# Will this change to a Trainium2 kernel pass its check?

The kernel runs 3 model parts in a row (persimmon, moonl, qwen317) on the 8 cores of one Trainium2 chip. It is written with Tile and Bass and kept as a source tree under src/, which a build step joins into one file. The check builds it, runs it in the instruction-level simulator with the race detector on, and compares the outputs with a reference. The source before the change passes.

## The change

~~~diff
--- a/src/common/places.py
+++ b/src/common/places.py
@@ -44,14 +44,15 @@
     "m_qT": (2, A + 10), "m_rot": (1.5, A + 12), "m_t1": (3, A + 13.5), "m_t2": (3, W + 121.5), "m_rotT": (1, W + 124.5),
     "m_qL": (5.75, A + 32), "m_p": (1.25, A + 56, A + 57.25, A + 58.5), "m_pT": (2, A + 18, A + 20), "m_mixL": (5.75, A + 24),
     "m_mixT": (2, A + 30), "m_one": (1 / 32, *(A + 55 + i / 32 for i in range(16))), "m_sq": (1, A + 38),
-    "m_x3": (6, A + 32), "m_h3": (2, A), "m_sqT": (2, A + 2), "m_x3_hi": (2, A + 4), "m_x3_lo": (2, A + 6), "m_root": (0.5, A + 8), "m_h3_all": (7.5, W + 88.5, W + 91, W + 96),
+    "m_x3": (6, A + 32), "m_h3": (2, A), "m_sqT": (2, A + 2), "m_x3_hi": (2, A + 4), "m_x3_lo": (2, A + 6), "m_root": (0.5, A + 8), "m_h3_all": (3.75, *(W + 88.5 + 3.75 * b for b in range(4))), "m_root_all": (2.5, W + 103.5),
+    "m_root_halves": (0.3125, A + 9.03125), "m_root_col": (1 / 32, A + 15.25),
     "m_hid": (5, A + 44), "m_hid_last": (0.125, A + 15), "m_th": (1.25, A + 10, A + 11.25), "m_gate": (1.25, A + 12.5, A + 13.75),
     "m_part": (3, W + 103.5, W + 88.5, A + 55, A + 58, W + 91.5), "m_arrived": (3, A, A + 3, A + 6, A + 16, A + 19), "m_y1": (3, W + 116),
 }
 QWEN = {
     "k_past": (4, A + 10, W + 106.5, W + 84, W + 110.5), "v_past": (16, W),
     "q_kT": (8, W + 16, A + 24), "q_w_qkv": (16, W + 60), "q_w_o": (8, W + 76),
-    "q_x_own": (0.75, A + 9.25), "q_mine": (1 / 32, A + 9), "q_xT_own": (0.375, W + 119), "q_xT": _const(4000, 3072), "q_yT": (0.375, W + 119.5),
+    "q_x_own": (0.75, A + 9.25), "q_mine": (1 / 32, A + 9), "q_over": (0.0625, A + 15.3125, A + 15.375), "q_eps_rows": (0.5, A + 13.9375), "q_eps": (1 / 32, A + 15.28125), "q_xT_own": (0.375, W + 119), "q_xT": _const(4000, 3072), "q_yT": (0.375, W + 119.5),
     "q_sqT": (3, W + 121), "q_h": (1, W + 31), "q_halves": (1, W + 32), "q_part": (1, W + 35), "q_arrived": (4, A + 39), "q_y2": (1, W + 44), "q_one": (0.125, W + 45),
     "q_qk": (1, W + 45.125), "q_u": (1, W + 46.125), "q_t": (1, W + 28), "q_sq2": (1, W + 29), "q_qkv": (0.75, W + 30),
     "q_qm": (1, A + 10), "q_p": (1, A + 11), "q_pT": (1, A + 12), "q_dot": (0.5, A + 13), "q_fresh": (0.0625, A + 13.5),
--- a/src/moonl/down.py
+++ b/src/moonl/down.py
@@ -42,6 +42,6 @@
     def add():
         for a, y in enumerate(ys):
             cols = slice(512 * a, 512 * a + 512)
-            ctx.nc.vector.tensor_tensor(plan.y[lo:hi, cols], y[lo:hi, :], plan.x3[lo:hi, cols], ALU.add)
+            ctx.nc.vector.scalar_tensor_tensor(plan.y[lo:hi, cols], y[lo:hi, :], plan.root_col[lo:hi, :], plan.x3[lo:hi, cols], ALU.mult, ALU.add)
     return add
 
--- a/src/moonl/oproj.py
+++ b/src/moonl/oproj.py
@@ -1,8 +1,7 @@
 from src.common import norms
-from src.common.exchange import gather_chunks
-from src.common.types import ACT, ALU, BF, ENGINES, F32, P
+from src.common.exchange import Exchange
+from src.common.types import ACT, ALU, BF, CORES, ENGINES, F32, P
 from src.moonl import config as c
-CHUNKS = (2, 4, 6)
 STEP = 3
 def blocks(ctx, plan, b):
     nc, n, y = ctx.nc, c.MY_TOKENS, ctx.mem.bank("m_x3T", [P, STEP, c.MY_TOKENS], F32, 4 + b)
@@ -17,33 +16,35 @@
     nc, n, count = ctx.nc, c.MY_TOKENS, c.KT // STEP
     own, sq = ctx.tile("m_h3", [P, c.KT, n], BF), ctx.tile("m_sqT", [P, c.KT, n], BF)
     plan.x3_hi, plan.x3_lo = ctx.tile("m_x3_hi", [P, c.KT, n], BF), ctx.tile("m_x3_lo", [P, c.KT, n], BF)
-    total, root = ctx.mem.bank("m_ss", [P, n], F32, 1), ctx.tile("m_root", [P, n], F32)
-    gain = lambda m: ctx.const.col("moonl_g_m", m)
+    total, plan.root = ctx.mem.bank("m_ss", [P, n], F32, 1), ctx.tile("m_root", [P, n], F32)
+    chunks = [ctx.tile("m_h3_all", [P, CORES, STEP * n], BF) for _ in range(count)]
+    plan.root_all = ctx.tile("m_root_all", [P, CORES, n], F32)
     def add_squares(b):
         for m in range(STEP * b, STEP * b + STEP):
             nc.tensor.matmul(total[:], ctx.const.ones[:], sq[:, m, :], start=m == 0, stop=m == c.KT - 1)
-    def halve(b, y):
-        part = slice(STEP * b, STEP * b + STEP)
-        nc.vector.tensor_copy(plan.x3_hi[:, part, :], y[:])
-        nc.vector.tensor_tensor(plan.x3_lo[:, part, :], y[:], plan.x3_hi[:, part, :], ALU.subtract)
-    with ctx.tc.manual_schedule(engines=ENGINES):
-        for b in range(count):
-            y = blocks(ctx, plan, b)
-            nc.scalar.activation(sq[:, STEP * b : STEP * b + STEP, :], y[:], ACT.Square)
+    with Exchange(ctx, [tile[:] for tile in [*chunks, plan.root_all]], "m_norm") as ex, ctx.tc.manual_schedule(engines=ENGINES):
+        for b, chunk in enumerate(chunks):
+            y, part = blocks(ctx, plan, b), slice(STEP * b, STEP * b + STEP)
+            for a in range(STEP):
+                nc.scalar.mul(own[:, STEP * b + a, :], y[:, a, :], ctx.const.col("moonl_g_m", STEP * b + a))
+            nc.scalar.activation(sq[:, part, :], y[:], ACT.Square)
+            ex.gather(chunk[:], own[:, part, :].rearrange("p k t -> p (k t)"))
             if b:
                 add_squares(b - 1)
-            if b < count - 1:
-                for a in range(STEP):
-                    nc.scalar.mul(own[:, STEP * b + a, :], y[:, a, :], gain(STEP * b + a))
-                halve(b, y)
+            nc.vector.tensor_copy(plan.x3_hi[:, part, :], y[:])
+            nc.vector.tensor_tensor(plan.x3_lo[:, part, :], y[:], plan.x3_hi[:, part, :], ALU.subtract)
         add_squares(count - 1)
-        norms.inverse_root(ctx, root[:], total[:], c.EPS, 1.0 / c.WIDTH)
-        for lo, hi in ((0, 2), (2, 6), (6, c.KT - STEP)):
-            nc.vector.tensor_tensor(own[:, lo:hi, :], own[:, lo:hi, :], root[:].unsqueeze(1).broadcast_to([P, hi - lo, n]), ALU.mult)
-        for a in range(STEP):
-            nc.vector.scalar_tensor_tensor(own[:, c.KT - STEP + a, :], y[:, a, :], gain(c.KT - STEP + a), root[:], ALU.mult, ALU.mult)
-        halve(count - 1, y)
-        plan.hg, plan.hg_arrived = gather_chunks(ctx, "m_norm", "m_h3_all", own[:].rearrange("p k t -> p (k t)"), n, CHUNKS)
+        norms.inverse_root(ctx, plan.root[:], total[:], c.EPS, 1.0 / c.WIDTH)
+        plan.hg = [(STEP * b, STEP * b + STEP, chunk) for b, chunk in enumerate(chunks)]
+        plan.hg_arrived = ex.gather(plan.root_all[:], plan.root[:])
+def root_column(ctx, plan):
+    nc, n, turned = ctx.nc, c.MY_TOKENS, ctx.mem.bank("m_root", [c.MY_TOKENS, 1], F32, 1)
+    halves, plan.root_col = ctx.tile("m_root_halves", [1, 2, n], BF), ctx.tile("m_root_col", [n, 1], F32)
+    nc.vector.tensor_copy(halves[:, 0, :], plan.root[0:1, :])
+    nc.vector.tensor_tensor(halves[:, 1, :], plan.root[0:1, :], halves[:, 0, :], ALU.subtract)
+    for k in range(2):
+        nc.tensor.matmul(turned[:], halves[:, k, :], ctx.const.ones[0:1, 0:1], start=k == 0, stop=k == 1)
+    nc.vector.tensor_copy(plan.root_col[:], turned[:])
 class Residual:
     def __init__(self, ctx, plan):
         self.ctx, self.plan, n = ctx, plan, c.MY_TOKENS
--- a/src/moonl/up.py
+++ b/src/moonl/up.py
@@ -32,16 +32,17 @@
                 if residual and lo == 0:
                     residual = residual.add(s)
         s.finish([plan.w_gu, *(h for _, _, h in plan.hg)], "full")
-        s.finish([plan.hid, *banks, *ths, *gates], "dve")
+        s.finish([plan.hid, plan.root_all, *banks, *ths, *gates], "dve")
         s.finish([plan.hid_last], "last")
 def _finish(ctx, plan, s, m, half, part, y, full, ths, gates):
     nc, pair = ctx.nc, s.count["dve"]
     th, gate = ths[pair % SLOTS], gates[pair % SLOTS]
     if part == 0:
-        s.wait("act", "full", full)
+        s.wait("dve", "full", full)
+        s.wait("act", "mid", s.add("mid", nc.vector.tensor_tensor(gate[:], y[:], plan.root_all[:, 4 * half : 4 * half + 4, :], ALU.mult)))
         s.wait("act", "dve", pair - SLOTS + 1)
-        s.wait("dve", "act", s.add("act", nc.scalar.activation(th[:], y[:], ACT.Tanh, scale=0.5)))
-        s.add("mid", nc.vector.scalar_tensor_tensor(gate[:], th[:], 1.0, y[:], ALU.add, ALU.mult))
+        s.wait("dve", "act", s.add("act", nc.scalar.activation(th[:], gate[:], ACT.Tanh, scale=0.5)))
+        s.add("mid", nc.vector.scalar_tensor_tensor(gate[:], th[:], 1.0, gate[:], ALU.add, ALU.mult))
         return
     out = plan.hid[:, m, :, 4 * half : 4 * half + 4, :].rearrange("p i r j -> p r i j")
     g4, u4 = (t.rearrange("p r (i j) -> p r i j", j=OWN) for t in (gate[:], y[:]))
--- a/src/qwen317/take.py
+++ b/src/qwen317/take.py
@@ -4,13 +4,16 @@
 from src.qwen317 import config as c
 OWN = slice(64, 80)
 BLOCKS = c.BEFORE // 128
-def prepare(ctx, plan, hi, lo):
+def prepare(ctx, plan, hi, lo, root):
     nc, mine = ctx.nc, ctx.mem.bank("q_mine", [P, 1], F32, 1)
     nc.tensor.matmul(mine[:], ctx.const.ones[OWN, :], plan.source[OWN, 16:17], start=True, stop=True)
     factor, plan.residual = ctx.tile("q_mine", [P, 1], F32), ctx.tile("q_x_own", [P, BLOCKS, c.BATCH], F32)
     nc.vector.tensor_copy(factor[:], mine[:])
     nc.vector.tensor_tensor(plan.residual[:], hi[:, :, OWN], lo[:, :, OWN], ALU.add)
-    nc.vector.tensor_scalar_mul(plan.residual[:], plan.residual[:], factor[:])
+    over = ctx.tile("q_over", [P, c.BATCH], F32)
+    nc.vector.reciprocal(over[:], root[:, OWN])
+    nc.vector.scalar_tensor_tensor(plan.residual[:], plan.residual[:], factor[:], over[:].unsqueeze(1).broadcast_to([P, BLOCKS, c.BATCH]),
+                                   ALU.mult, ALU.mult)
 def part(ctx, plan, hid, w_down):
     nc = ctx.nc
     ps, count = Banks(ctx, "q_part", [1]).next([P, BLOCKS, c.BATCH], F32), hid.shape[1]
@@ -37,12 +40,25 @@
     nc.vector.tensor_copy(y[:], ps[:])
     nc.scalar.activation(plan.squares[:].rearrange("p k (r b) -> p k r b", b=c.BATCH),
                          y[:].unsqueeze(2).broadcast_to([P, BLOCKS, times, c.BATCH]), ACT.Square)
+def epsilon(ctx, plan, root_all):
+    nc, over, times = ctx.nc, ctx.tile("q_over", [P, c.BATCH], F32), c.ROWS // c.BATCH
+    rows, column = ctx.tile("q_eps_rows", [1, 2, c.ROWS], BF), ctx.mem.bank("q_eps", [c.ROWS, 1], F32, 1)
+    plan.eps = ctx.tile("q_eps", [c.ROWS, 1], F32)
+    nc.vector.tensor_tensor(over[:], root_all[:, c.SOURCE, OWN], root_all[:, c.SOURCE, OWN], ALU.mult)
+    nc.vector.reciprocal(over[:], over[:])
+    by_row = lambda tile: tile.rearrange("p (r b) -> p r b", b=c.BATCH)
+    wide = over[0:1, :].unsqueeze(1).broadcast_to([1, times, c.BATCH])
+    nc.vector.tensor_copy(by_row(rows[:, 0, :]), wide)
+    nc.vector.tensor_tensor(by_row(rows[:, 1, :]), wide, by_row(rows[:, 0, :]), ALU.subtract)
+    for k in range(2):
+        nc.tensor.matmul(column[:], rows[:, k, :], ctx.const.ones[0:1, 0:1], start=k == 0, stop=k == 1)
+    nc.vector.tensor_scalar_mul(plan.eps[:], column[:], c.EPS)
 def norm(ctx, plan):
     nc, sums = ctx.nc, Banks(ctx, "q_ss", [1]).next([c.ROWS, 1], F32)
     one = plan.one = ctx.tile("q_one", [c.ROWS, 32], F32)
     for k in range(c.KT):
         nc.tensor.matmul(sums[:], plan.squares[:, k % BLOCKS, :], ctx.const.ones[:, 0:1], start=k == 0, stop=k == c.KT - 1)
-    nc.scalar.activation(one[:, 2:3], sums[:], ACT.Ln, bias=ctx.const.eps[c.EPS][:], scale=1.0 / c.WIDTH)
+    nc.scalar.activation(one[:, 2:3], sums[:], ACT.Ln, bias=plan.eps[:], scale=1.0 / c.WIDTH)
     nc.scalar.activation(one[:, 0:1], one[:, 2:3], ACT.Exp, scale=-0.5)
     nc.scalar.activation(one[:, 1:2], one[:, 2:3], ACT.Exp, scale=-1.0)
 
--- a/src/schedule.py
+++ b/src/schedule.py
@@ -86,7 +86,8 @@
     for quarter in range(4):
         q_loads.turn_keys(ctx, after, quarter, keys[quarter], ring)
     ctx.stage()
-    take.prepare(ctx, after, plan.x3_hi, plan.x3_lo)
+    m_oproj.root_column(ctx, plan)
+    take.prepare(ctx, after, plan.x3_hi, plan.x3_lo, plan.root)
     out.prepare(ctx, after)
     ctx.stage()
     ctx.stream.hold(plan.hg_arrived)
@@ -107,6 +108,7 @@
         q_loads.output(ctx, plan)
         output.store(1, plan.arrived)
         m_down.tile(ctx, before, 0)
+        take.epsilon(ctx, plan, before.root_all)
         m_down.tile(ctx, before, 1)
         take.total(ctx, plan)
         ps = q_heads.project(ctx, plan)
~~~

## Review

The change gathers unnormalised m_h3 chunks and the root apart, and moves the normalisation into up, down and take. The first question is how src/schedule.py orders the stages around m_oproj, take.prepare, m_up and take.epsilon.

~~~text
$ cat -n src/schedule.py | sed -n '50,129p'
50	    q_loads.masks(ctx, later := Qwen())
51	    q_loads.table_rows(ctx, later)
52	    finish = down.run(ctx, plan, lambda a: moonl_begins(ctx, plan, after, a), lambda a: load_ahead(ctx, plan, after, later, a))
53	    ctx.stage()
54	    return finish, later
55	def load_ahead(ctx, before, plan, later, a):
56	    if a in (1, 2):
57	        ctx.stream.hold(before.sent[a])
58	        m_loads.o(ctx, plan, a - 1)
59	    if a == 1:
60	        m_loads.turn_lift(ctx, plan)
61	        q_loads.tables(ctx, later)
62	def moonl_begins(ctx, before, plan, a):
63	    plan.y0 = before.y
64	    if a < latent.CHUNKS:
65	        latent.squares(ctx, plan, a)
66	    if a == latent.CHUNKS - 1:
67	        latent.norm(ctx, plan)
68	def moonl(ctx, plan, after, finish_before):
69	    latent.turn_own(ctx, plan)
70	    latent.project(ctx, plan)
71	    with ctx.tc.manual_schedule(engines={mybir.EngineType.PE}):
72	        query.run(ctx, plan, lambda: latent.turn_all(ctx, plan))
73	        finish_before()
74	    output = exchange.Publish(ctx, "0", 0, plan.y0, [(0, p.TILES)])
75	    output.send()
76	    ctx.stream.hold(plan.lat_arrived)
77	    keys = [q_loads.keys(ctx, quarter) for quarter in range(4)]
78	    m_loads.o(ctx, plan, 2)
79	    m_loads.gate_up(ctx, plan)
80	    m_attention.run(ctx, plan)
81	    m_attention.lift(ctx, plan)
82	    ctx.stage()
83	    m_oproj.run(ctx, plan)
84	    ctx.stage()
85	    ring = Banks(ctx, "kT", [2, 3, 4, 5])
86	    for quarter in range(4):
87	        q_loads.turn_keys(ctx, after, quarter, keys[quarter], ring)
88	    ctx.stage()
89	    take.prepare(ctx, after, plan.x3_hi, plan.x3_lo)
90	    out.prepare(ctx, after)
91	    ctx.stage()
92	    ctx.stream.hold(plan.hg_arrived)
93	    m_loads.down(ctx, plan)
94	    q_loads.weights(ctx, after)
95	    q_loads.values(ctx, after)
96	    output.store(0)
97	    m_up.run(ctx, plan)
98	    ctx.stage()
99	    return output
100	def moonl_ends_and_qwen(ctx, before, plan, output):
101	    ctx.const.log_and_exp(ctx)
102	    m_down.begin(ctx, before)
103	    sends = m_down.Sends(ctx, before)
104	    with ctx.tc.manual_schedule(engines=ENGINES):
105	        take.part(ctx, plan, before.hid_last, before.w_down)
106	        ctx.stream.hold(plan.arrived)
107	        q_loads.output(ctx, plan)
108	        output.store(1, plan.arrived)
109	        m_down.tile(ctx, before, 0)
110	        m_down.tile(ctx, before, 1)
111	        take.total(ctx, plan)
112	        ps = q_heads.project(ctx, plan)
113	        take.norm(ctx, plan)
114	        q_heads.norm_and_turn(ctx, plan, ps)
115	        sends.first((0, 1), ctx.trigger)
116	        m_down.tile(ctx, before, 4)
117	        sends.tile(4)
118	        q_attention.queries(ctx, plan)
119	        m_down.collect(ctx, before, (0, 1))()
120	        exchange.publish(ctx, "1_a", 1, before.y, [(0, 2)])
121	        ctx.stage()
122	        m_down.tile(ctx, before, 2, ("act",))
123	        sends.tile(2)
124	        s = q_attention.scores(ctx, plan)
125	        q_attention.softmax(ctx, plan, s)
126	        m_down.tile(ctx, before, 3, ("act",))
127	        sends.tile(3)
128	        add = m_down.collect(ctx, before, (4,))
129	        q_attention.mix(ctx, plan)
~~~

Lines 82 to 98 of src/schedule.py show m_oproj.run, then turn_keys on banks 2 to 5, take.prepare, and m_up.run; line 92 holds a stream on plan.hg_arrived. The next question is which tiles of src/common/places.py overlap the new places of m_h3_all, m_root_all, m_root_halves, m_root_col, q_over, q_eps_rows and q_eps.

~~~text
$ cat -n src/common/places.py | sed -n '1,75p'
1	SBUF_KB = 207.5
2	W, A = 16.5, 145.0
3	def _const(byte, size):
4	    return (size / 1024, byte / 1024)
5	CONST = {
6	    "ident": _const(0, 256), "mask": _const(256, 256), "ones": _const(512, 256), "pick": _const(768, 32),
7	    "first_rows": _const(8096, 4096),
8	    "vec": _const(800, 480), "eps": (32 / 1024, 1280 / 1024, 1312 / 1024), "own16": _const(1344, 32), "own": _const(1376, 192),
9	    "source": _const(9248, 96), "vec_rows": _const(1632, 256), "vec_raw": _const(1888, 32), "vec_down": _const(1920, 64), "pick_i": _const(2848, 1152),
10	    "stats": (160 / 1024, *((2144 + 160 * i) / 1024 for i in range(4))),
11	    "rows": _const(4000, 4096),
12	    "b_up_row": _const(4000, 2048), "gb": _const(6048, 1024), "products": (0.5, 7072 / 1024, 7584 / 1024), "kind": _const(1984, 128), "rank": _const(2112, 32),
13	    "b_up_kinds": _const(16800, 64), "root_kinds": _const(16864, 32),
14	    "x_own": _const(8096, 4096),
15	    "q_raw": _const(8096, 1024), "q_raw_row": _const(9472, 1024), "own_row": _const(9120, 64), "head": _const(9184, 32), "head_block": _const(9216, 32),
16	    "table": _const(12192, 3072), "swing": _const(15264, 1536),
17	    "m_turn_k": _const(12192, 512), "m_turn_q": _const(12704, 512), "m_cs": _const(13216, 256),
18	    "spread": _const(7840, 256), "q_table": _const(13472, 2048), "of_batch": _const(15520, 1024),
19	}
20	PERSIMMON = {
21	    "w_qk_in": (4, *(W + 24 + 4 * n for n in range(4))), "w_v_in": (4, W + 40, W + 44), "w_qkv": (24, W),
22	    "w_o": (16, *(W + 24 + 16 * a for a in range(4))),
23	    "w_up": (16, *(W + 88.5 + 16 * m for m in range(2))),
24	    "w_down": (8, W, W + 8, W + 16, W + 120.5),
25	    "h": (24, A), "b_qkv": (1.5, A + 59.5), "bias": (1.5, W + 124.5), "moments": (1 / 32, 1568 / 1024, 1600 / 1024, 2784 / 1024, 2816 / 1024), "b_col": (1, A + 57),
26	    "x_half": (2, W + 88.5, W + 90.5), "x": (4, *(W + 92.5 + 4 * i for i in range(5))), "n1": (4, *(W + 112.5 + 4 * i for i in range(3))),
27	    "qT": (6, A + 24), "kT": (3, A + 30), "v": (3, A + 33), "sq": (2, A + 36), "qn": (2, A + 38, A + 40), "turned": (1, A + 42, A + 43),
28	    "tmp": (2, A + 44), "p": (1.5, A + 47, A + 48.5, A + 50), "pT": (1.5, A + 51.5, A + 53, A + 54.5),
29	    "one": (1 / 32, *(A + 56 + i / 32 for i in range(15))), "mix_out": (3, A + 56.5), "mix_in": (3, A + 59.5),
30	    "cs": (0.375, A + 46), "gain_swap": (0.125, A + 46.375), "gains": (0.25, A + 46.5), "gain_row": (0.25, A + 46.75),
31	    "shift": (1 / 32, A + 56.5 - 1 / 32), "minus_mean": (0.21875, A + 46.6875), "unit": (0.1875, A + 46.5),
32	    "sq2": (3, A + 51), "x1_hi": (3, A + 56.5), "x1_lo": (3, A + 32), "mean2": (0.375, A + 45), "root2": (0.375, A + 45.375),
33	    "rank_values": (0.375, A + 45.75), "rank_rounded": (0.1875, A + 46.125), "rank_all": (1.5, A + 36), "root_col": (1 / 32, A + 55.75, A + 55.75 + 1 / 32),
34	    "x1": (8, A + 24), "h2": (3.1875, A + 24), "h2_all": (6, A, A + 6, A + 12, A + 18),
35	    "hid": (12, A + 39), "relu": (1.5, A + 51, A + 52.5, A + 54), "y0": (4, A + 51),
36	    "part": (6, A + 56, A + 32), "arrived": (6, *(A + 6 * a for a in range(4))),
37	}
38	MOONL = {
39	    "m_w_q": (54, W + 24), "m_w_kv": (10.5, W + 78),
40	    "m_w_lift": (18, W + 88.5), "m_w_kT": (9, W + 106.5),
41	    "m_w_o": (12, W, W + 12, A + 39),
42	    "m_w_gu": (24, W + 24), "m_w_down": (12, W + 48),
43	    "m_n1": (3, W + 115.5), "m_h": (2, W + 118.5), "m_lat_own": (1, W + 120.5), "m_lat": (5, A), "m_latT": (5, A + 5),
44	    "m_qT": (2, A + 10), "m_rot": (1.5, A + 12), "m_t1": (3, A + 13.5), "m_t2": (3, W + 121.5), "m_rotT": (1, W + 124.5),
45	    "m_qL": (5.75, A + 32), "m_p": (1.25, A + 56, A + 57.25, A + 58.5), "m_pT": (2, A + 18, A + 20), "m_mixL": (5.75, A + 24),
46	    "m_mixT": (2, A + 30), "m_one": (1 / 32, *(A + 55 + i / 32 for i in range(16))), "m_sq": (1, A + 38),
47	    "m_x3": (6, A + 32), "m_h3": (2, A), "m_sqT": (2, A + 2), "m_x3_hi": (2, A + 4), "m_x3_lo": (2, A + 6), "m_root": (0.5, A + 8), "m_h3_all": (7.5, W + 88.5, W + 91, W + 96),
48	    "m_hid": (5, A + 44), "m_hid_last": (0.125, A + 15), "m_th": (1.25, A + 10, A + 11.25), "m_gate": (1.25, A + 12.5, A + 13.75),
49	    "m_part": (3, W + 103.5, W + 88.5, A + 55, A + 58, W + 91.5), "m_arrived": (3, A, A + 3, A + 6, A + 16, A + 19), "m_y1": (3, W + 116),
50	}
51	QWEN = {
52	    "k_past": (4, A + 10, W + 106.5, W + 84, W + 110.5), "v_past": (16, W),
53	    "q_kT": (8, W + 16, A + 24), "q_w_qkv": (16, W + 60), "q_w_o": (8, W + 76),
54	    "q_x_own": (0.75, A + 9.25), "q_mine": (1 / 32, A + 9), "q_xT_own": (0.375, W + 119), "q_xT": _const(4000, 3072), "q_yT": (0.375, W + 119.5),
55	    "q_sqT": (3, W + 121), "q_h": (1, W + 31), "q_halves": (1, W + 32), "q_part": (1, W + 35), "q_arrived": (4, A + 39), "q_y2": (1, W + 44), "q_one": (0.125, W + 45),
56	    "q_qk": (1, W + 45.125), "q_u": (1, W + 46.125), "q_t": (1, W + 28), "q_sq2": (1, W + 29), "q_qkv": (0.75, W + 30),
57	    "q_qm": (1, A + 10), "q_p": (1, A + 11), "q_pT": (1, A + 12), "q_dot": (0.5, A + 13), "q_fresh": (0.0625, A + 13.5),
58	    "q_mix": (0.1875, A + 13.625),
59	}
60	PLACES = CONST | PERSIMMON | MOONL | QWEN
~~~

Line 49 of src/common/places.py and the diff together show a shared place: the diff puts m_root_all (2.5 KB) at W + 103.5, where m_part has its first place (3 KB), while take.epsilon is to read root_all after m_down.tile 0. The next question is when src/moonl/down.py allocates and writes m_part.

~~~text
$ cat -n src/moonl/down.py | sed -n '1,48p'
1	from src.common import order, sums
2	from src.common.arena import Banks
3	from src.common.exchange import Exchange
4	from src.common.pipeline import Pipeline
5	from src.common.types import ALU, BF, F32, OWN, P
6	from src.moonl import config as c
7	def begin(ctx, plan):
8	    plan.arrived = {i: ctx.tile("m_arrived", [P, c.WIDTH], BF) for i in range(c.TILES)}
9	    plan.y, plan.parts = ctx.tile("m_y1", [c.MY_TOKENS, c.WIDTH], BF), {}
10	    plan.pipe, plan.ring, plan.sums = Pipeline(ctx, "m_down"), Banks(ctx, "m_down", (0, 2, 3)), Banks(ctx, "m_sum", [6, 7, 1])
11	def tile(ctx, plan, i, engines=("act", "dve")):
12	    nc, part = ctx.nc, ctx.tile("m_part", [P, c.WIDTH], BF)
13	    banks = [plan.ring.next([P, 512], F32) for _ in range(c.WIDTH // 512)]
14	    with plan.pipe.section() as s:
15	        for a, y in enumerate(banks):
16	            cols = slice(512 * a, 512 * a + 512)
17	            for k in range(c.HT):
18	                last = nc.tensor.matmul(y[:], plan.hid[:, k, i].rearrange("p r j -> p (r j)"), plan.w_down[:, k, cols],
19	                                        start=k == 0, stop=k == c.HT - 1)
20	            engine = engines[(a + i) % len(engines)]
21	            s.wait(engine, "full", s.add("full", last))
22	            s.add(engine, nc.scalar.mul(part[:, cols], y[:], 0.5) if engine == "act" else nc.vector.tensor_scalar_mul(part[:, cols], y[:], 0.5))
23	            s.finish([y], engine)
24	        s.finish([plan.hid, plan.w_down], "full")
25	        s.finish([part], "act", "dve")
26	    plan.parts[i] = part
27	class Sends:
28	    def __init__(self, ctx, plan):
29	        self.ctx, self.plan = ctx, plan
30	    def first(self, tiles, behind):
31	        with Exchange(self.ctx, [tile[:] for tile in self.plan.arrived.values()], "m_down") as self.exchange:
32	            for i in tiles:
33	                self.tile(i)
34	                order.behind(self.ctx, self.exchange.trigger, behind, "the decode layer's rows go first")
35	    def tile(self, i):
36	        self.exchange.scatter(self.plan.arrived[i][:], self.plan.parts[i][:], "R (S j) f -> S (R j) f", j=OWN)
37	def collect(ctx, plan, tiles):
38	    n, lo, hi = c.MY_TOKENS, 32 * (OWN * min(tiles) // 32), OWN * (max(tiles) + 1)
39	    ys = [plan.sums.next([n, 512], F32) for _ in range(c.WIDTH // 512)]
40	    for a, y in enumerate(ys):
41	        sums.groups(ctx, y, lambda i: plan.arrived[i][:, 512 * a : 512 * a + 512], tiles, False)
42	    def add():
43	        for a, y in enumerate(ys):
44	            cols = slice(512 * a, 512 * a + 512)
45	            ctx.nc.vector.tensor_tensor(plan.y[lo:hi, cols], y[lo:hi, :], plan.x3[lo:hi, cols], ALU.add)
46	    return add
~~~

Line 12 of src/moonl/down.py allocates m_part at every tile call, and src/schedule.py line 109 runs tile 0 before the new take.epsilon, so m_part may evict root_all. The question is how src/common/arena.py picks the next place and frees earlier tiles there.

~~~text
$ cat -n src/common/arena.py | sed -n '1,40p'
1	from contextlib import ExitStack
2	from src.common.places import PLACES, SBUF_KB
3	KB = 1024
4	BANK = 2 * KB
5	SIZE = {"bfloat16": 2, "float32": 4}
6	class Arena:
7	    def __init__(self, tc):
8	        self.stack, self.count, self.turns = ExitStack(), 0, {}
9	        self.sb = self.stack.enter_context(tc.sbuf_pool(name="arena", bufs=1))
10	        self.ps = self.stack.enter_context(tc.psum_pool(name="banks", bufs=1))
11	    def _tag(self, name):
12	        self.count += 1
13	        return f"{name}_{self.count}"
14	    def tile(self, name, shape, dtype):
15	        size, *slots = PLACES[name]
16	        turn = self.turns[name] = self.turns.get(name, -1) + 1
17	        offset, need = int(slots[turn % len(slots)] * KB), SIZE[dtype.name]
18	        for n in shape[1:]:
19	            need *= n
20	        assert need <= size * KB and offset + need <= SBUF_KB * KB and offset % 32 == 0, (name, need, size, offset)
21	        return self.sb.tile(shape, dtype, name=name, tag=self._tag(name), offset=offset)
22	    def bank(self, name, shape, dtype, bank):
23	        return self.ps.tile(shape, dtype, name=name, tag=self._tag(name), offset=bank * BANK)
24	    def close(self):
25	        self.stack.close()
26	class Banks:
27	    def __init__(self, ctx, name, banks):
28	        self.mem, self.name, self.banks, self.turn = ctx.mem, name, list(banks), 0
29	    def next(self, shape, dtype):
30	        bank = self.banks[self.turn % len(self.banks)]
31	        self.turn += 1
32	        return self.mem.bank(self.name, shape, dtype, bank)
~~~

src/moonl/down.py lines 23 to 25 end each section with finish calls on tiles and banks, and the changed up.py adds root_all to one. The question is what finish does to a tile in src/common/pipeline.py.

~~~text
$ cat -n src/common/pipeline.py | sed -n '1,60p'
1	ENGINE = {"act": "scalar", "dve": "vector"}
2	class Pipeline:
3	    def __init__(self, ctx, name, counters=("full", "act", "dve")):
4	        self.ctx, self.name, self.sections = ctx, name, 0
5	        for c in counters:
6	            if c not in ctx.counters:
7	                ctx.counters[c] = ctx.tc.alloc_semaphore(c)
8	        self.sem = {c: ctx.counters[c] for c in counters}
9	    def section(self):
10	        self.sections += 1
11	        return Section(self)
12	class Section:
13	    def __init__(self, pipe):
14	        self.nc, self.sem, self.done = pipe.ctx.nc, pipe.sem, {}
15	        self.count = dict.fromkeys(pipe.sem, 0)
16	        self.guard = pipe.ctx.tc.tile_critical(name=f"{pipe.name}_{pipe.sections}", done=self.done)
17	    def __enter__(self):
18	        self.guard.__enter__()
19	        return self
20	    def __exit__(self, *error):
21	        self.finish([], *self.count)
22	        return self.guard.__exit__(*error)
23	    def add(self, counter, instruction):
24	        instruction.then_inc(self.sem[counter], 1)
25	        self.count[counter] += 1
26	        return self.count[counter]
27	    def wait(self, engine, counter, count):
28	        if count > 0:
29	            getattr(self.nc, ENGINE.get(engine, engine)).wait_ge(self.sem[counter], count)
30	    def finish(self, tiles, *counters):
31	        for c in counters:
32	            if self.count[c]:
33	                self.done.setdefault((self.sem[c], self.count[c]), []).extend(tiles)
~~~

The question is what order src/moonl/up.py gives to full, mid, act and dve waits that the change edits.

~~~text
$ cat -n src/moonl/up.py | sed -n '1,65p'
1	from src.common.arena import Banks
2	from src.common.pipeline import Pipeline
3	from src.common.types import ACT, ALU, BF, CORES, F32, OWN, P
4	from src.moonl import config as c
5	from src.moonl import oproj
6	RING, SLOTS = 6, 2
7	def run(ctx, plan):
8	    nc, n = ctx.nc, c.MY_TOKENS
9	    plan.hid = ctx.tile("m_hid", [P, c.HT, c.TILES, CORES, OWN], BF)
10	    plan.hid_last = ctx.tile("m_hid_last", [P, c.HT, OWN], BF)
11	    ring = Banks(ctx, "m_gu", range(2, 2 + RING))
12	    banks = [ring.next([P, 4, n], F32) for _ in range(RING)]
13	    ths, gates = ([ctx.tile(name, [P, 4, n], F32) for _ in range(SLOTS)] for name in ("m_th", "m_gate"))
14	    pairs, residual = [(m, half) for m in range(c.HT) for half in range(2)], oproj.Residual(ctx, plan)
15	    with Pipeline(ctx, "m_up", ("full", "act", "mid", "dve", "last")).section() as s:
16	        for group in (pairs[: RING // 2], *([pair] for pair in pairs[RING // 2 :])):
17	            ys = {}
18	            for m, half in group:
19	                at = pairs.index((m, half))
20	                s.wait("tensor", "dve", at - RING // 2 + 1)
21	                for part in range(2):
22	                    ys[m, half, part] = banks[(2 * at + part) % RING]
23	            for lo, hi, h in plan.hg:
24	                h4 = h[:].rearrange("p r (k t) -> p r k t", t=n)
25	                for (m, half, part), y in ys.items():
26	                    for k in range(lo, hi):
27	                        last = nc.tensor.matmul(y[:], plan.w_gu[:, part, k, 128 * m : 128 * m + 128], h4[:, 4 * half : 4 * half + 4, k - lo, :],
28	                                                start=k == 0, stop=k == c.KT - 1)
29	                    if hi == c.KT:
30	                        full = s.add("full", last)
31	                        _finish(ctx, plan, s, m, half, part, y, full, ths, gates)
32	                if residual and lo == 0:
33	                    residual = residual.add(s)
34	        s.finish([plan.w_gu, *(h for _, _, h in plan.hg)], "full")
35	        s.finish([plan.hid, *banks, *ths, *gates], "dve")
36	        s.finish([plan.hid_last], "last")
37	def _finish(ctx, plan, s, m, half, part, y, full, ths, gates):
38	    nc, pair = ctx.nc, s.count["dve"]
39	    th, gate = ths[pair % SLOTS], gates[pair % SLOTS]
40	    if part == 0:
41	        s.wait("act", "full", full)
42	        s.wait("act", "dve", pair - SLOTS + 1)
43	        s.wait("dve", "act", s.add("act", nc.scalar.activation(th[:], y[:], ACT.Tanh, scale=0.5)))
44	        s.add("mid", nc.vector.scalar_tensor_tensor(gate[:], th[:], 1.0, y[:], ALU.add, ALU.mult))
45	        return
46	    out = plan.hid[:, m, :, 4 * half : 4 * half + 4, :].rearrange("p i r j -> p r i j")
47	    g4, u4 = (t.rearrange("p r (i j) -> p r i j", j=OWN) for t in (gate[:], y[:]))
48	    s.wait("dve", "full", full)
49	    s.wait("dve", "mid", s.count["mid"])
50	    if half:
51	        s.add("last", nc.vector.tensor_tensor(plan.hid_last[:, m, :], g4[:, 3, c.TILES - 1], u4[:, 3, c.TILES - 1], ALU.mult))
52	    for a in range(4):
53	        last = nc.vector.tensor_tensor(out[:, a], g4[:, a], u4[:, a], ALU.mult)
54	    s.add("dve", last)
~~~

Lines 14 to 21 of src/common/arena.py give a fixed byte offset to each tile with no check on who lies there, so the pool of Tile decides what happens to root_all when m_part takes W + 103.5. src/moonl/up.py line 35 and src/common/pipeline.py line 33 only list root_all as done. The question is what docs say of pools, release, overlap and critical sections.

~~~text
$ grep -rnE 'release|overlap|tile_critical|critical|offset=|manual_schedule' docs
(library or docs, not printed)
~~~

The docs search pointed to docs/trainium-docs/programming-models/02-tile.md line 29 for pool tiles with an offset, without the rule itself. The question is at which lines of that page tile offsets, critical sections and instruction order stand.

~~~text
$ grep -rnE '^#+ |offset|deadlock' docs/trainium-docs/programming-models/02-tile.md
(library or docs, not printed)
~~~

Line 48 of docs/trainium-docs/programming-models/02-tile.md says of tiles placed with an offset that a tile is first written only after the last use of those which were written before it on the same bytes. For m_part that would make tile 0 wait for take.epsilon. take.epsilon stands after m_down.tile 0 at the new line of src/schedule.py, inside a manual_schedule block whose engine set is ENGINES. The question is what ENGINES means in src/common.

~~~text
$ grep -rnE 'ENGINES|manual_schedule|def stage|schedule_boundary|new_scope|OWN =|MY_TOKENS =|CORES =|SOURCE =|ROWS =|BATCH =' src
src/qwen317/config.py:9:ROWS = GROUPS * PAIR
src/qwen317/config.py:10:SOURCE = 7
src/qwen317/take.py:5:OWN = slice(64, 80)
src/moonl/config.py:10:MY_TOKENS = TILES * OWN
src/moonl/config.py:11:ROWS = PAIRS * OWN
src/moonl/attention.py:43:    with ctx.tc.manual_schedule(engines={mybir.EngineType.PE}):
src/moonl/oproj.py:3:from src.common.types import ACT, ALU, BF, ENGINES, F32, P
src/moonl/oproj.py:29:    with ctx.tc.manual_schedule(engines=ENGINES):
src/schedule.py:4:from src.common.types import ENGINES
src/schedule.py:71:    with ctx.tc.manual_schedule(engines={mybir.EngineType.PE}):
src/schedule.py:104:    with ctx.tc.manual_schedule(engines=ENGINES):
src/common/ctx.py:12:    def stage(self):
src/common/consts.py:4:ROWS = [("persimmon_g_a", 16), ("persimmon_b_a", 16)]
src/common/consts.py:7:DOWN = ("persimmon_b_down", 16)
src/common/exchange.py:87:            if arm.logical % CORES == 0:
src/common/types.py:7:ENGINES = {mybir.EngineType.PE, mybir.EngineType.Activation, mybir.EngineType.DVE}
src/common/types.py:8:CORES = 8
src/common/types.py:11:OWN = P // CORES
src/persimmon/down.py:5:from src.common.types import ALU, BF, ENGINES, F32, OWN, P
src/persimmon/down.py:36:    with Exchange(ctx, [t[:] for t in plan.arrived], "down") as ex, ctx.tc.manual_schedule(engines=ENGINES):
src/persimmon/config.py:11:MY_TOKENS = TILES * OWN
src/persimmon/ln2.py:4:from src.common.types import ACT, ALU, AX, BF, CORES, ENGINES, F32, P
src/persimmon/ln2.py:52:    with Exchange(ctx, [tile[:] for _, _, tile in chunks] + [plan.ranks_all[:]], "ln2") as ex, ctx.tc.manual_schedule(engines=ENGINES):
src/persimmon/attention.py:4:from src.common.types import BF, CORES, ENGINES, F32, P
src/persimmon/attention.py:48:    with ctx.tc.manual_schedule(engines=ENGINES | {mybir.EngineType.Pool}):
~~~

Line 7 of src/common/types.py puts PE, Activation and DVE in ENGINES, so schedule.py line 104 keeps each of these three engines in its own written order inside the region. The question is whether manual schedule in 02-tile.md keeps traced order absolutely and what happens when a wait contradicts it.

~~~text
$ cat -n docs/trainium-docs/programming-models/02-tile.md | sed -n '182,230p'
(library or docs, not printed)
~~~

02-tile.md says at line 48 that the first write of a tile placed with an offset comes after the last use of tiles written before it on those bytes, at line 184 that inside a manual_schedule region each listed engine keeps written order, and at line 206 that the compile stops there with a deadlock if an instruction's pool slot can be freed by nothing but a later instruction of its own engine. The question is what lines 123 to 181 say of sections and whether done lists change that.

~~~text
$ cat -n docs/trainium-docs/programming-models/02-tile.md | sed -n '123,181p'
(library or docs, not printed)
~~~

The new oproj opens an Exchange and a manual_schedule together, as src/persimmon/ln2.py line 52 does. The question is whether ln2 lines 40 to 95 gather in the same form.

~~~text
$ cat -n src/persimmon/ln2.py | sed -n '40,95p'
40	    sums = [ctx.mem.bank("sum2", [P, n], F32, bank) for bank in (4, 5)]
41	    part = lambda tile, b: tile[:, slice(*PARTS[b]), :]
42	    chunks = [(lo, lo + CHUNK, ctx.tile("h2_all", [P, CORES, CHUNK * n], BF)) for lo in range(0, c.KT, CHUNK)]
43	    plan.ranks_all = ctx.tile("rank_all", [P, CORES, n], BF)
44	    def add_up(b):
45	        for total, values in zip(sums, (hi, sq)):
46	            for m in range(*PARTS[b]):
47	                nc.tensor.matmul(total[:], ctx.const.ones[:], values[:, m, :], start=m == 0, stop=m == c.KT - 1)
48	    def rest(b):
49	        for m in range(*PARTS[b]):
50	            nc.vector.scalar_tensor_tensor(lo[:, m, :], ps[b][:, m - PARTS[b][0], :], ctx.const.b_down[:, m : m + 1], hi[:, m, :],
51	                                           ALU.add, ALU.subtract)
52	    with Exchange(ctx, [tile[:] for _, _, tile in chunks] + [plan.ranks_all[:]], "ln2") as ex, ctx.tc.manual_schedule(engines=ENGINES):
53	        waiting = list(chunks)
54	        for b in range(len(PARTS)):
55	            oproj.bank(ctx, plan, b)
56	            nc.vector.tensor_copy(part(hi, b), ps[b][:])
57	            for m in range(*PARTS[b]):
58	                evac.copy(ctx, own[:, m, :], hi[:, m, :], ctx.const.col("persimmon_g_m", m), on="act" if m % 2 else "dve")
59	            nc.scalar.activation(part(sq, b), part(hi, b), ACT.Square)
60	            if b:
61	                add_up(b - 1)
62	            if waiting[0][1] == PARTS[b][1]:
63	                first, behind, tile = waiting.pop(0)
64	                ex.gather(tile[:], own[:, first:behind, :].rearrange("p k t -> p (k t)"))
65	            if b < last:
66	                rest(b)
67	        add_up(last)
68	        nc.scalar.mul(mean[:], sums[0][:], 1.0 / c.WIDTH)
69	        nc.vector.tensor_tensor(root[:], mean[:], mean[:], ALU.mult)
70	        nc.vector.scalar_tensor_tensor(root[:], sums[1][:], 1.0 / c.WIDTH, root[:], ALU.mult, ALU.subtract)
71	        nc.scalar.activation(root[:], root[:], ACT.Ln, bias=ctx.const.eps[c.EPS][:])
72	        nc.scalar.activation(root[:], root[:], ACT.Exp, scale=0.5)
73	        values, rounded = ctx.tile("rank_values", [P, n], F32), ctx.tile("rank_rounded", [P, n], BF)
74	        nc.vector.tensor_scalar_mul(values[:], mean[:], plan.rank[:, 1:2])
75	        nc.vector.scalar_tensor_tensor(values[:], root[:], plan.rank[:, 0:1], values[:], ALU.mult, ALU.add)
76	        nc.vector.tensor_copy(rounded[:], values[:])
77	        nc.vector.scalar_tensor_tensor(plan.ranks, rounded[:], plan.rank[:, 2:3], values[:], ALU.mult, ALU.add)
78	        rest(last)
79	        plan.hg_arrived = ex.gather(plan.ranks_all[:], plan.ranks)
80	        plan.hg = chunks
81	def residual(ctx, plan):
82	    nc, n, ring = ctx.nc, c.MY_TOKENS, Banks(ctx, "x1", [6, 4, 5, 7])
83	    roots, plan.scale = ctx.mem.bank("root", [n, 1], F32, 7), ctx.tile("root_col", [n, 1], F32)
84	    nc.tensor.matmul(roots[:], plan.ranks[0:RANK, :], plan.root_kinds[0:RANK, :], start=True, stop=True)
85	    square = ctx.tile("root_col", [n, 1], F32)
86	    nc.vector.tensor_copy(plan.scale[:], roots[:])
87	    nc.vector.tensor_tensor(square[:], plan.scale[:], plan.scale[:], ALU.mult)
88	    nc.vector.reciprocal(plan.scale[:], square[:])
89	    plan.x1 = ctx.tile("x1", [n, c.WIDTH], F32)
90	    for a in range(c.WIDTH // 512):
91	        rows = ring.next([n, 512], F32)
92	        for m in range(4):
93	            for k, half in enumerate(plan.x1_halves):
94	                nc.tensor.matmul(rows[:, 128 * m : 128 * m + 128], half[:, 4 * a + m, :], ctx.const.ident[:], start=k == 0, stop=k == 1)
95	        nc.scalar.activation(plan.x1[:, 512 * a : 512 * a + 512], rows[:], ACT.Identity, bias=plan.shift[:, 1:2])
~~~

Lines 123 to 181 of 02-tile.md say that Tile keeps waits for body instructions with done lists; ln2.py line 52 already combines Exchange and manual_schedule. The question for the check is whether m_part and m_root_all produce the deadlock.

## Verdict

1. The change gathers unnormalised m_h3 chunks and the root apart; root_all gets W + 103.5 to W + 106 (2.5 KB) and is read in up.py and in take.epsilon.
2. m_part's first place in places.py line 49 is W + 103.5 to W + 106.5. arena.py lines 16 to 21 hand it to the first m_part, which down.py line 12 allocates in m_down.tile 0. Before, m_h3_all ended at W + 96 + 7.5 = W + 103.5, so it did not reach that place.
3. The new schedule writes take.epsilon after m_down.tile 0, inside manual_schedule(engines=ENGINES) at schedule.py line 104; types.py line 7 lists DVE there.
4. Tile makes the first write of m_part wait for the last use of root_all, which is epsilon's first DVE product. In tile 0, engines[(a + i) % 2] puts column block 1 on DVE, ahead of epsilon. DVE therefore waits for its own later instruction. 02-tile.md names this case: the compile stops with a deadlock.
5. Other places: m_root_halves overlaps q_x_own, but outside manual order and with Tile's waits. q_eps_rows lies on m_gate and k_past bytes, likely dead by then.
6. Open: whether the waits cover the reuse of gate on DVE in up.py from pair p-2; the F32 root gather was not traced in the library. Both weigh less, since the build likely stops first.

Forecast: deadlock.

## The check

~~~text
tile_stack_persimmon_moonl_qwen317.py: 46 modules, 1935 lines
E   concourse.bass_interp.DeadlockException: Deadlock detected!
E   Tile m_part_4696 (needed by I-6210, InstRemoteWaitInc from src/common/pipeline.py:18) is waiting for a slot of tag 'm_part_568' of pool 'arena' (bufs=1); live tiles on the bytes of that tag's free slots: m_root_all_3893.
E   If tiles on the same bytes must be live at the same time, give one of them other bytes, for example with offset= or a larger ring window.
Core 0 deadlocked waiting for tile slot m_part_4696 (space=SB, bytes=393216, tag=Some("m_part_568_arena_95")) in I-6210
(cores stuck: [0]; every core's waits and its program are in check.log)
1 failed
~~~

## Finding the cause

The check stops with m_part waiting while m_root_all is live on its bytes, as line 49 of src/common/places.py suggested. W + 116 to W + 118.5 looks free between m_n1 and m_y1. The question is where src uses n1, m_n1, m_y1 and plan.y.

~~~text
$ grep -rnE 'm_n1|m_y1|plan\.y\b|before\.y\b|\.n1\b|"m_h"|"n1"|"m_t2"' src
src/moonl/latent.py:16:    rows = ctx.tile("m_n1", [n, c.WIDTH], BF)
src/moonl/latent.py:18:    plan.n1 = rows
src/moonl/latent.py:21:    plan.h = ctx.tile("m_h", [P, c.KT, n], BF)
src/moonl/latent.py:22:    turn.with_gain(ctx, Banks(ctx, "m_turn", [6, 7]), plan.n1, lambda k: plan.h[:, k, :], "moonl_g_a")
src/moonl/latent.py:32:    plan.t1, plan.t2 = ctx.tile("m_t1", [n, c.HEADS, c.ROT], F32), ctx.tile("m_t2", [n, c.HEADS, c.ROT], F32)
src/moonl/down.py:9:    plan.y, plan.parts = ctx.tile("m_y1", [c.MY_TOKENS, c.WIDTH], BF), {}
src/moonl/down.py:45:            ctx.nc.vector.scalar_tensor_tensor(plan.y[lo:hi, cols], y[lo:hi, :], plan.root_col[lo:hi, :], plan.x3[lo:hi, cols], ALU.mult, ALU.add)
src/schedule.py:63:    plan.y0 = before.y
src/schedule.py:122:        exchange.publish(ctx, "1_a", 1, before.y, [(0, 2)])
src/schedule.py:133:        out.begin(ctx, plan, before.y)
src/schedule.py:134:        out.send(ctx, plan, before.y)
src/schedule.py:138:        exchange.publish(ctx, "1_b", 1, before.y, [(2, 4)], direct=True)
src/common/places.py:26:    "x_half": (2, W + 88.5, W + 90.5), "x": (4, *(W + 92.5 + 4 * i for i in range(5))), "n1": (4, *(W + 112.5 + 4 * i for i in range(3))),
src/common/places.py:43:    "m_n1": (3, W + 115.5), "m_h": (2, W + 118.5), "m_lat_own": (1, W + 120.5), "m_lat": (5, A), "m_latT": (5, A + 5),
src/common/places.py:44:    "m_qT": (2, A + 10), "m_rot": (1.5, A + 12), "m_t1": (3, A + 13.5), "m_t2": (3, W + 121.5), "m_rotT": (1, W + 124.5),
src/common/places.py:50:    "m_part": (3, W + 103.5, W + 88.5, A + 55, A + 58, W + 91.5), "m_arrived": (3, A, A + 3, A + 6, A + 16, A + 19), "m_y1": (3, W + 116),
src/persimmon/down.py:27:    nc.vector.scalar_tensor_tensor(plan.y[:, cols], y[:], plan.scale[:], plan.x1[:, cols], ALU.mult, ALU.add)
src/persimmon/down.py:30:    plan.y = ctx.tile("y0", [c.MY_TOKENS, c.WIDTH], BF)
src/persimmon/ln1.py:18:    nc, n, at = ctx.nc, ctx.tile("n1", [P, c.WIDTH], BF), 0
~~~

The output gives only one stuck slot. The question is which of the lines in check.log name m_root_all, m_part or other waiting tiles, so that a second cycle is not missed.

~~~text
$ grep -rnE 'm_root|m_part|waiting for|take.py|live tiles' check.log
2:Core 0, ins I-6211, InstRemoteWaitInc from src/common/pipeline.py:18 deadlocked waiting for instruction I-6210, InstRemoteWaitInc from src/common/pipeline.py:18 to start in instruction I-6211
3:Core 0, ins I-6212, InstRemoteWaitInc from src/common/pipeline.py:18 deadlocked waiting for instruction I-6211, InstRemoteWaitInc from src/common/pipeline.py:18 to start in instruction I-6212
4:Core 0, ins I-6213, InstRemoteWaitInc from src/common/pipeline.py:18 deadlocked waiting for instruction I-6212, InstRemoteWaitInc from src/common/pipeline.py:18 to start in instruction I-6213
5:Core 0, ins I-6214, InstNoOp from src/common/pipeline.py:18 deadlocked waiting for instruction I-6212, InstRemoteWaitInc from src/common/pipeline.py:18 to start in instruction I-6214
6:Core 0, ins I-6214, InstNoOp from src/common/pipeline.py:18 deadlocked waiting for instruction I-6213, InstRemoteWaitInc from src/common/pipeline.py:18 to start in instruction I-6214
7:Core 0, ins I-6214, InstNoOp from src/common/pipeline.py:18 deadlocked waiting for instruction I-6210, InstRemoteWaitInc from src/common/pipeline.py:18 to start in instruction I-6214
8:Core 0, ins I-6214, InstNoOp from src/common/pipeline.py:18 deadlocked waiting for instruction I-6211, InstRemoteWaitInc from src/common/pipeline.py:18 to start in instruction I-6214
9:Core 0, ins I-4701, BassTileCriticalSection from src/common/pipeline.py:18 deadlocked waiting for instruction I-6212, InstRemoteWaitInc from src/common/pipeline.py:18 to start in instruction I-4701
10:Core 0, ins I-4701, BassTileCriticalSection from src/common/pipeline.py:18 deadlocked waiting for instruction I-6213, InstRemoteWaitInc from src/common/pipeline.py:18 to start in instruction I-4701
11:Core 0, ins I-4701, BassTileCriticalSection from src/common/pipeline.py:18 deadlocked waiting for instruction I-6210, InstRemoteWaitInc from src/common/pipeline.py:18 to start in instruction I-4701
12:Core 0, ins I-4701, BassTileCriticalSection from src/common/pipeline.py:18 deadlocked waiting for instruction I-6214, InstNoOp from src/common/pipeline.py:18 to start in instruction I-4701
13:Core 0, ins I-4701, BassTileCriticalSection from src/common/pipeline.py:18 deadlocked waiting for instruction I-6211, InstRemoteWaitInc from src/common/pipeline.py:18 to start in instruction I-4701
14:Core 0, ins I-4720, InstRemoteWaitInc from src/common/pipeline.py:22 deadlocked waiting for instruction I-4701, BassTileCriticalSection from src/common/pipeline.py:18 to start in instruction I-4720
15:Core 0, ins I-4721, InstRemoteWaitInc from src/common/pipeline.py:22 deadlocked waiting for instruction I-6210, InstRemoteWaitInc from src/common/pipeline.py:18 to complete in instruction I-4721
16:Core 0, ins I-4721, InstRemoteWaitInc from src/common/pipeline.py:22 deadlocked waiting for instruction I-4701, BassTileCriticalSection from src/common/pipeline.py:18 to start in instruction I-4721
[cut]
~~~

Line 50 of the changed src/common/places.py puts m_y1 at W + 116, and src/moonl/down.py line 9 allocates it in begin. The question is whether the rest of the schedule after line 100 writes it before take.epsilon.

~~~text
$ cat -n src/schedule.py | sed -n '98,150p'
98	    m_up.run(ctx, plan)
99	    ctx.stage()
100	    return output
101	def moonl_ends_and_qwen(ctx, before, plan, output):
102	    ctx.const.log_and_exp(ctx)
103	    m_down.begin(ctx, before)
104	    sends = m_down.Sends(ctx, before)
105	    with ctx.tc.manual_schedule(engines=ENGINES):
106	        take.part(ctx, plan, before.hid_last, before.w_down)
107	        ctx.stream.hold(plan.arrived)
108	        q_loads.output(ctx, plan)
109	        output.store(1, plan.arrived)
110	        m_down.tile(ctx, before, 0)
111	        take.epsilon(ctx, plan, before.root_all)
112	        m_down.tile(ctx, before, 1)
113	        take.total(ctx, plan)
114	        ps = q_heads.project(ctx, plan)
115	        take.norm(ctx, plan)
116	        q_heads.norm_and_turn(ctx, plan, ps)
117	        sends.first((0, 1), ctx.trigger)
118	        m_down.tile(ctx, before, 4)
119	        sends.tile(4)
120	        q_attention.queries(ctx, plan)
121	        m_down.collect(ctx, before, (0, 1))()
122	        exchange.publish(ctx, "1_a", 1, before.y, [(0, 2)])
123	        ctx.stage()
124	        m_down.tile(ctx, before, 2, ("act",))
125	        sends.tile(2)
126	        s = q_attention.scores(ctx, plan)
127	        q_attention.softmax(ctx, plan, s)
128	        m_down.tile(ctx, before, 3, ("act",))
129	        sends.tile(3)
130	        add = m_down.collect(ctx, before, (4,))
131	        q_attention.mix(ctx, plan)
132	        add()
133	        out.begin(ctx, plan, before.y)
134	        out.send(ctx, plan, before.y)
135	        m_down.collect(ctx, before, (2, 3))()
136	        warm.pe(ctx, 4, before.w_down[:, 0, :512], 2)
137	        out.store(ctx, plan)
138	        exchange.publish(ctx, "1_b", 1, before.y, [(2, 4)], direct=True)
139	def run(ctx):
140	    first, second = Persimmon(), Moonl()
141	    finish, third = persimmon(ctx, first, second)
142	    output = moonl(ctx, second, third, finish)
143	    moonl_ends_and_qwen(ctx, second, third, output)
~~~

check.log line 9 shows the critical section waiting for I-6212, and schedule.py lines 110 to 121 show before.y written by collect after epsilon. The question left is whether docs say that reads then writes on one DVE count as a race.

~~~text
$ grep -rnE 'same[- ]engine|same engine|one engine'"'"'s|write[- ]after[- ]read|WAR\b' docs/trainium-docs
(library or docs, not printed)
~~~

The gate tile of up.py is now first written on DVE behind a wait on full. The question is which lines of the simulator in lib/concourse treat same-engine accesses in the race detector.

~~~text
$ grep -rnE 'same.engine|same_engine|in.order (engine|completion)|program order' lib/concourse/bass_interp.py
(library or docs, not printed)
~~~

The gate reuse stays open. src/moonl/latent.py line 16 and down.py line 9 use the bytes from W + 115.5 and W + 116. The question is whether m_root_all at W + 116 ends the slot wait.

The message names m_part waiting for its bytes while m_root_all is live on them. Line 50 of the changed src/common/places.py gives the first m_part W + 103.5 to W + 106.5, and the change put m_root_all at W + 103.5 to W + 106 on line 47. src/schedule.py line 110 writes m_down.tile 0, which allocates that m_part and writes it in its section, and line 111 reads root_all in take.epsilon after it. Line 105 keeps DVE in written order. check.log line 9 shows the section waiting for I-6212, and lines 2 and 3 lead from there back to I-6210, which needs the slot. So the section waits for the last reader of root_all and that reader stands behind the section. The new entry on line 47 set it off.

~~~diff
--- a/src/common/places.py
+++ b/src/common/places.py
@@ -44,7 +44,7 @@
     "m_qT": (2, A + 10), "m_rot": (1.5, A + 12), "m_t1": (3, A + 13.5), "m_t2": (3, W + 121.5), "m_rotT": (1, W + 124.5),
     "m_qL": (5.75, A + 32), "m_p": (1.25, A + 56, A + 57.25, A + 58.5), "m_pT": (2, A + 18, A + 20), "m_mixL": (5.75, A + 24),
     "m_mixT": (2, A + 30), "m_one": (1 / 32, *(A + 55 + i / 32 for i in range(16))), "m_sq": (1, A + 38),
-    "m_x3": (6, A + 32), "m_h3": (2, A), "m_sqT": (2, A + 2), "m_x3_hi": (2, A + 4), "m_x3_lo": (2, A + 6), "m_root": (0.5, A + 8), "m_h3_all": (3.75, *(W + 88.5 + 3.75 * b for b in range(4))), "m_root_all": (2.5, W + 103.5),
+    "m_x3": (6, A + 32), "m_h3": (2, A), "m_sqT": (2, A + 2), "m_x3_hi": (2, A + 4), "m_x3_lo": (2, A + 6), "m_root": (0.5, A + 8), "m_h3_all": (3.75, *(W + 88.5 + 3.75 * b for b in range(4))), "m_root_all": (2.5, W + 116),
     "m_root_halves": (0.3125, A + 9.03125), "m_root_col": (1 / 32, A + 15.25),
     "m_hid": (5, A + 44), "m_hid_last": (0.125, A + 15), "m_th": (1.25, A + 10, A + 11.25), "m_gate": (1.25, A + 12.5, A + 13.75),
     "m_part": (3, W + 103.5, W + 88.5, A + 55, A + 58, W + 91.5), "m_arrived": (3, A, A + 3, A + 6, A + 16, A + 19), "m_y1": (3, W + 116),
~~~

The build likely gets past the m_part slot, since W + 116 to W + 118.5 is next written as m_y1 in collect, after epsilon. The check likely passes; the open risk is the reuse of gate on DVE in up.py.

~~~text
tile_stack_persimmon_moonl_qwen317.py: 46 modules, 1935 lines
Relative error of output 0 in the simulator: 3.818e-03
Relative error of output 1 in the simulator: 5.214e-03
Relative error of output 2 in the simulator: 5.512e-03
1 passed
~~~

## Why

In src/common/places.py the change put m_root_all inside the first place of m_part, at W + 103.5. In src/schedule.py, m_down.tile 0, whose section writes that m_part, is written before take.epsilon, which reads root_all on DVE; both stand in one manual_schedule region that lists DVE. The section thus waited for bytes whose last reader stood behind it, and Tile's scheduler stopped the build, naming m_part as waiting and m_root_all as live. Moving m_root_all alone to W + 116 made the check pass, which isolates the shared place; the written order was not varied.

To carry away: the build failed with a tile's last reader written behind the section that overwrites its bytes, and held where, as with m_h3_all at W + 88.5, the reading in m_up was written ahead of the overwriting m_down.tile 1.

Read before the verdict: src/schedule.py:50-129, src/common/places.py:1-75, src/moonl/down.py:1-48, src/common/arena.py:1-40, src/common/pipeline.py:1-60, src/moonl/up.py:1-65, docs/trainium-docs/programming-models/02-tile.md:182-230, docs/trainium-docs/programming-models/02-tile.md:123-181, src/persimmon/ln2.py:40-95.
